# Will this change to a Trainium2 kernel pass its check?

The kernel runs 3 model parts in a row (loftr, citri, dsdec) on the 8 cores of one Trainium2 chip. It is written with Tile and Bass and kept as a source tree under src/, which a build step joins into one file. The check builds it, runs it in the instruction-level simulator with the race detector on, and compares the outputs with a reference. The source before the change passes.

## The change

~~~diff
--- a/src/citri/down.py
+++ b/src/citri/down.py
@@ -3,7 +3,7 @@
 from src.citri.plan import WDOWN
 from src.common import stream
 from src.common.gemm import block, product
-from src.common.ops import AF, OP, spread
+from src.common.ops import AF, OP
 W, BANK = 14, 5
 def begin(k, n):
     a = k.a
@@ -43,15 +43,6 @@
         nc.scalar.wait_ge(k.pe, n.pe + i + 1)
         nc.scalar.activation(out=a.psend[:, o, :], in_=out, func=AF.Identity, bias=a.vc2[:, at:at + 1]).then_inc(k.act, 1)
     return n._replace(pe=n.pe + len(blocks), act=n.act + len(blocks))
-def rest(k, n):
-    pool, a = k.nc.gpsimd, k.a
-    pool.wait_ge(k.dve, n.dve)
-    pool.wait_ge(k.pair.parts, HALF)
-    pool.tensor_tensor(a.yT[:], a.precv[:], spread(a.gl[:, 2, :], 2, 128), OP.mult).then_inc(k.pool, 1)
-    pool.wait_ge(k.pool, n.pool + 1)
-    z = a.yT[:].rearrange("p (h b) t -> p h b t", h=2)
-    pool.tensor_tensor(z, z, spread(a.y0o[:], 1, 2), OP.add).then_inc(k.pool, 1)
-    return n._replace(pool=n.pool + 2)
 def own(k, n, blocks):
     for o in blocks:
         ins = product(k, k.a.f32(6 + o // 4)[:, o % 4 * 128:o % 4 * 128 + 128], ((block(k.a.wdown, i, o), k.a.hid2[:, i, 0, 0:128]) for i in range(8)))
@@ -59,11 +50,20 @@
             ins.then_inc(k.pe, 1)
             n = n._replace(pe=n.pe + 1)
     return n
-def gated(k, n, pe, pool):
+def scaled(k, n, pe):
+    for o in range(8):
+        k.nc.scalar.wait_ge(k.pe, pe - 1 + o // 4)
+        k.nc.scalar.mul(k.a.yT[:, o, :], k.a.f32(6 + o // 4)[:, o % 4 * 128:o % 4 * 128 + 128], k.a.gl[:, 2, o:o + 1]).then_inc(k.act, 1)
+    return n._replace(act=n.act + 8)
+def gated(k, n, act):
     nc, a = k.nc, k.a
-    nc.vector.wait_ge(k.pool, pool)
+    nc.vector.wait_ge(k.pair.parts, HALF)
     for o in range(8):
-        nc.vector.wait_ge(k.pe, pe - 1 + o // 4)
-        nc.vector.scalar_tensor_tensor(a.y1T[:, o, :], a.f32(6 + o // 4)[:, o % 4 * 128:o % 4 * 128 + 128], a.gl[:, 2, o:o + 1], a.yT[:, o, :], OP.mult, OP.add).then_inc(k.dve, 1)
-    return n._replace(dve=n.dve + 8)
+        nc.vector.scalar_tensor_tensor(a.y1T[:, o, :], a.precv[:, o, :], a.gl[:, 2, o:o + 1], a.y0o[:, o % 4, :], OP.mult, OP.add).then_inc(k.dve, 1)
+    nc.vector.wait_ge(k.act, act)
+    for h in range(2):
+        s = slice(4 * h, 4 * h + 4)
+        nc.vector.wait_ge(k.dve, n.dve + 4 * h + 4)
+        nc.vector.tensor_tensor(a.y1T[:, s, :], a.y1T[:, s, :], a.yT[:, s, :], OP.add).then_inc(k.dve, 1)
+    return n._replace(dve=n.dve + 10)
 
--- a/src/citri/out.py
+++ b/src/citri/out.py
@@ -1,7 +1,7 @@
 def turn(k, n, dve, mark):
     nc, a = k.nc, k.a
     for b in range(8):
-        nc.tensor.wait_ge(k.dve, dve - 7 + b)
+        nc.tensor.wait_ge(k.dve, dve - 1 + b // 4)
         ins = nc.tensor.transpose(a.bf(6)[:, b * 128:b * 128 + 128], a.y1T[:, b, :], a.ident[:])
     ins.then_inc(k.pe, 1)
     nc.scalar.wait_ge(k.pe, n.pe + 1)
--- a/src/citri/plan.py
+++ b/src/citri/plan.py
@@ -1,8 +1,8 @@
-WUP, WDOWN, WSQ, WEX = 4, 6, 7, 8
+WUP, WDOWN, WSQ, WEX = 11, 13, 14, 15
 DENSE = (
-    "ones10 vc2 diag wup wdown wsq wex vr3 vc3 csb cs turn ub mu2 c2 c2q rs3 gb2 hid2 pat wq3 qs qpad whose "
+    "ones10 vc2 diag wup wdown wsq wex vr3 vc3 csb cs turn ub mu2 c2 c2q rs3 gb2 hid2 pat wq3 rot lat2 lat3 lat4 lat5 latT2 qs qpad whose "
 )
 PAIR = (
-    "ident brow pat y0o gb2 h3p psend vc2 wup wdown wsq ysb wgate wupg wuk wukT wkv lat0 lat1 lat2 lat3 lat4 lat5 rot latT0 latT1 "
+    "ident brow pat y0o gb2 h3p psend vc2 wdown wsq ysb wuk wukT wkv lat3 lat4 lat5 latT3 latT4 latT5 "
 )
 
--- a/src/common/arena.py
+++ b/src/common/arena.py
@@ -47,18 +47,18 @@
 ]
 W1 = [("wk", [128, 4, 512], BF), ("wv", [128, 4, 512], BF), ("wq", [128, 4, 512], BF), ("wo", [128, 4, 512], BF)]
 W1B = [("wdown", [128, 8, 1024], BF)]
+W1C = [("wupg", [128, 16, 384], BF)]
 W2 = [("wmup", [128, 4, 1024], BF), ("wmdown", [128, 8, 512], BF)]
 W2B = [("wgate", [128, 16, 384], BF), ("hidall", [128, 8, 144], BF), ("fall", [128, 8, 96], BF)]
 W3 = [("wup", [128, 8, 1024], BF)]
 W3B = [(f"wuv{b}", [128, 2048], BF) for b in range(4)]
-W4 = [("wupg", [128, 16, 384], BF)]
+W4 = [(f"latT{b}", [128, 4, 512], BF) for b in range(3)]
 DIAG = [("diag", [128, 8, 11, 128], BF)]
-DIAGB = [(f"latT{b}", [128, 4, 512], BF) for b in range(6)]
-OWN = [("wq3", [128, 16, 384], BF), ("wsq", [128, 8, 128], BF), ("wex", [128, 1024], BF), *((f"lat{b}", [128, 4, 512], BF) for b in range(6)),
+DIAGB = [("wq3", [128, 16, 384], BF), ("wo3", [128, 16, 256], BF)]
+DIAGC = [("wdown3", [128, 24, 256], BF)]
+OWN = [*((f"latT{b}", [128, 4, 512], BF) for b in range(3, 6)), ("wsq", [128, 8, 128], BF), ("wex", [128, 1024], BF), *((f"lat{b}", [128, 4, 512], BF) for b in range(6)),
        ("rot", [128, 6, 4, 64], BF),
        ("wkv", [128, 16, 72], BF), ("wuk", [128, 4, 2, 128], BF), ("wukT", [128, 2, 512], BF)]
-LATE = [("wdown3", [128, 24, 256], BF)]
-LATE2 = [("wo3", [128, 16, 256], BF)]
 def plan():
     spots, marks = {}, {}
     def put(mark, base, items, room=None):
@@ -75,15 +75,16 @@
     put("act3b", c, ACT3B, 12832)
     e = put("w1", d, W1)
     put("w1b", d, W1B, e - d)
+    put("w1c", d, W1C, e - d)
     f = put("w2", e, W2)
     put("w2b", e, W2B, f - e)
     h = put("w3", f, W3)
     put("w3b", f, W3B, h - f)
     f = put("w4", h, W4)
-    g = max(put("diag", f, DIAG), put("diagb", f, DIAGB))
+    g = put("diag", f, DIAG)
+    put("diagb", f, DIAGB, g - f)
+    put("diagc", f, DIAGC, 12288)
     put("own", g, OWN)
-    put("late", g, LATE, 12288)
-    put("late2", spots["rot"][0], LATE2, 9472)
     return spots, marks
 class Arena:
     def __init__(self, nc):
--- a/src/common/exchange.py
+++ b/src/common/exchange.py
@@ -1,7 +1,9 @@
 from src.common.cores import CHIP_ARMS, engines, target
 EVERY = [list(range(8))]
-def broadcast(tc, *moves):
+def broadcast(tc, *moves, before=None):
     with tc.collective(replica_groups=EVERY, shared_outs=[dst for dst, _, _ in moves], sems=len(moves)) as cc:
+        if before:
+            before()
         incs = [cc.remote_dma_broadcast_einops(dst, src, remote_sem=recv, **pattern) for (dst, src, pattern), recv in zip(moves, cc.sems)]
         for (dst, _, _), recv, inc in zip(moves, cc.sems, incs):
             cc.wait_inc(recv, inc, acquire=[dst])
--- a/src/dsdec/cache.py
+++ b/src/dsdec/cache.py
@@ -13,7 +13,7 @@
         for h in range(2):
             k.nc.tensor.wait_ge(*((k.dve, dve) if h else (k.act, act)))
             if h == 0:
-                stream.wait(k.nc.tensor, k, LAT + first + i)
+                stream.wait(k.nc.tensor, k, LAT[first + i])
             cols = [slice(128 * (2 * h + c), 128 * (2 * h + c) + 128) for c in range(2)]
             transposes.turn(k, pair[h], ((k.a.lat[first + i][:, j, cols[c]], c * 512 + j * 128) for c in range(2) for j in range(4))).then_inc(k.pe, 1)
     return n._replace(pe=n.pe + 2 * len(banks))
--- a/src/dsdec/load.py
+++ b/src/dsdec/load.py
@@ -4,18 +4,17 @@
     return tile[:, :, 0:352], k.ins["dsdec_w_" + name].rearrange("(b p) c -> p b c", p=128), ()
 def values(k, b):
     return k.a.wuv[b][:], k.ins["dsdec_w_uv"].rearrange("(b p) h e -> p b (h e)", p=128)[:, b], ()
-def second(k):
-    a, ins = k.a, k.ins
-    return [(a.wq3[:], ins["dsdec_w_q"].rearrange("(b p) c -> p b c", p=128), ()), (a.wuk[:], ins["dsdec_w_uk"].rearrange("(b p) h e -> p b h e", p=128), ()),
-            *(cache(k, b) for b in range(2))]
-def rest(k):
-    return [*(cache(k, b) for b in range(2, 6)), (k.a.rot[:], k.ins["dsdec_rot_past"].rearrange("b (p j) c -> p b j c", p=128), ())]
+def keys(k):
+    return k.a.wuk[:], k.ins["dsdec_w_uk"].rearrange("(b p) h e -> p b h e", p=128), ()
+def second(k, conv):
+    return [(k.a.wq3[:], k.ins["dsdec_w_q"].rearrange("(b p) c -> p b c", p=128), ((k.pe, conv),)),
+            (k.a.rot[:], k.ins["dsdec_rot_past"].rearrange("b (p j) c -> p b j c", p=128), ())]
 def latent(k):
     k.nc.sync.dma_start(out=k.a.wkv[:], in_=k.ins["dsdec_w_kv"].rearrange("(b p) c -> p b c", p=128)).then_inc(k.small.latent, 16)
 def third(k):
-    return [columns_of(k, k.a.wgate, "gate"), columns_of(k, k.a.wupg, "up")]
+    return [*(values(k, b) for b in range(4)), columns_of(k, k.a.wgate, "gate")]
 def fourth(k):
-    return [*(values(k, b) for b in range(4)), (k.a.wo3[:], k.ins["dsdec_w_o"].rearrange("(b p) c -> p b c", p=128), ())]
+    return [(k.a.wo3[:], k.ins["dsdec_w_o"].rearrange("(b p) c -> p b c", p=128), ()), columns_of(k, k.a.wupg, "up")]
 def sixth(k):
     w = k.ins["dsdec_w_down"].rearrange("(r i) c -> i r c", r=8)
     t = k.a.wdown3[:].rearrange("p (r o) c -> p r o c", o=3)
--- a/src/dsdec/plan.py
+++ b/src/dsdec/plan.py
@@ -1,11 +1,10 @@
-WQ, WUK, LAT, ROT, WGATE, WUP, WUV, WO, WDOWN = 9, 10, 11, 17, 18, 19, 20, 24, 25
+LAT, WUK, WQ, ROT, WUV, WGATE, WO, WUP, WDOWN = (1, 2, 3, 5, 6, 7), 8, 16, 17, 18, 22, 23, 24, 25
 GATE = (
-    "ident eps e2r sq sqb vc2 gl wex x3f x3 x3q xg vc3 r3 r3c ones10 wq3 wkv qn qr turn wukT rot rotT lat2 lat3 lat4 lat5 latT2 latT3 latT4 latT5 wgate wupg "
-    "wdown hid2 precv yT y0o y1T "
+    "ident eps e2r sq sqb vc2 gl wex x3f x3 x3q xg vc3 r3 r3c ones10 wq3 wkv qn qr turn wukT rot rotT wuv0 wuv1 wuv2 wuv3 wgate wdown hid2 precv yT y0o y1T "
 )
 ATTEND = (
     "ones5 ident eps qall qpad kvall latn lsq gc krt turn latT0 latT1 latT2 latT3 latT4 latT5 rotT newT P smx dg PT whose pn PTn lat0 lat1 lat2 lat3 lat4 lat5 ctxT wuv0 wuv1 wuv2 "
-    "wuv3 wo3 fall "
+    "wuv3 wo3 wupg fall "
 )
 PROJECT = (
     "ones5 wo3 mixall "
--- a/src/dsdec/query.py
+++ b/src/dsdec/query.py
@@ -57,7 +57,7 @@
     nc.vector.wait_ge(k.pe, n.pe + 2)
     nc.vector.tensor_copy(qs[0:64, 8:10], a.f32(0)[0:64, 0:96].rearrange("p (i s b) -> p i s b", i=2, s=8)).then_inc(mark, 1)
     return n._replace(pe=n.pe + 2)
-def scatter(k):
+def scatter(k, before):
     exchange.broadcast(k.tc, (k.a.kvall[:], k.a.kvs[:], dict(rearrange="R (S b) c -> S b R c")),
-                       (k.a.qall[:].rearrange("p r i b -> p r (i b)"), k.a.qs[:].rearrange("p s i b -> p (s i b)"), dict(rearrange="R p (S f) -> S p R f")))
+                       (k.a.qall[:].rearrange("p r i b -> p r (i b)"), k.a.qs[:].rearrange("p s i b -> p (s i b)"), dict(rearrange="R p (S f) -> S p R f")), before=before)
 
--- a/src/dsdec/vectors.py
+++ b/src/dsdec/vectors.py
@@ -35,8 +35,7 @@
         for i in range(3):
             k.nc.vector.memset(a.whose[32 * i:32 * i + 32, t, 3 * t + i:3 * t + i + 1], 1.0).then_inc(k.dve, 1)
     return n._replace(dve=n.dve + 7, pool=n.pool + 2)
-def pads(k, n):
-    for t in (k.a.wgate, k.a.wupg):
-        k.nc.gpsimd.memset(t[:, :, 352:384], 0.0).then_inc(k.pool, 1)
-    return n._replace(pool=n.pool + 2)
+def pad(k, n, w):
+    k.nc.gpsimd.memset(w[:, :, 352:384], 0.0).then_inc(k.pool, 1)
+    return n._replace(pool=n.pool + 1)
 
--- a/src/loftr/load.py
+++ b/src/loftr/load.py
@@ -1,6 +1,7 @@
 import concourse.bass as bass
 from src.citri import load as citri
 from src.common import consts, stream
+from src.dsdec import load as cache
 from src.dsdec import vectors as dsdec
 from src.loftr.plan import WQ
 def weights(k, *names):
@@ -28,7 +29,7 @@
     bias(sp, k.small.loftr, 3, "b_o")
     consts.rows(sp, k.small.loftr, a.vr1b, [ins["loftr_" + v] for v in ("g_m", "b_m", "b_mup", "b_mdown")])
     sp.wait_ge(k.small.values, 32)
-    stream.run(k, WQ, weights(k, "w_q", "w_o"))
+    stream.run(k, WQ, [*weights(k, "w_q"), *(cache.cache(k, b) for b in range(2))])
     citri.vectors(k)
     dsdec.vectors(k)
 def columns(k, n):
--- a/src/loftr/plan.py
+++ b/src/loftr/plan.py
@@ -1,7 +1,7 @@
-WQ, WO, WMUP, WMDOWN = range(4)
+WQ, WO, WMUP, WMDOWN = 0, 4, 9, 10
 STATE = (
-    "ident ones5 ones10 ones11 e0 eps edge x vr1 vr1b brow vc1 xh st1 mv1 rs1 hT neg ek kk vv qT sn sd wk wv wq wo vr2 vr2b vc2 gl vr3 "
-    "gc csb "
+    "ident ones5 ones10 ones11 e0 eps edge x vr1 vr1b brow vc1 xh st1 mv1 rs1 hT neg ek kk vv qT sn sd wk wv wq vr2 vr2b vc2 gl vr3 "
+    "gc csb lat0 lat1 latT0 latT1 "
 )
 DENSE = (
     "ident e0 eps edge sall sn sd qT neg mixT x brow wo x1b ones5 mu1 c1 c1q rs2 h2 gb1 vc1 wmup hid1 wmdown y0c y0o "
--- a/src/schedule.py
+++ b/src/schedule.py
@@ -28,23 +28,28 @@
         n = kv.activate(k, n, p.pe)
         n = kv.state(k, n, k.mark.state)
         n = query.project(k, n)
+        n = cache.latents(k, n, 0, ((2, 3, 0), (6, 7, 0)))
         n = load2.taps(k, n)
         n = load2.columns(k, n)
         n = load.columns(k, n)
         n = consts.means(k, n)
         n = state.blank(k, n)
-        consts.warm(k, 3, 24)
         close(k, n, "state")
     return n
 def second(k, n):
     a = k.a
-    with section(k, "dense", "0123", plan1.DENSE + plan2.DENSE, ("h3", 1, "h3 wuk lat0 lat1", "4567"), ("y0r", 3, "y0r")):
+    with section(k, "dense", "0123", plan1.DENSE + plan2.DENSE, ("h3", 1, "h3 wuk", "4567"), ("y0r", 3, "y0r")):
         stream.behind(k, 1)
         n = vectors.columns(k, n)
         n = mlp.bias(k, n)
         n = norm2.bias(k, n)
         n = conv.diagonals(k, n, range(8))
         n = down.begin(k, n)
+        stream.run(k, plan3.LAT[2], [load3.cache(k, 2)])
+        stream.run(k, plan1.WO, load.weights(k, "w_o"))
+        stream.run(k, plan3.LAT[3], [*(load3.cache(k, b) for b in range(3, 6)), load3.keys(k)])
+        n = cache.latents(k, n, 2, ((1, 6, 0),))
+        consts.warm(k, 5, 16)
         n = state.total(k, n)
         n = query.mix(k, n)
         n = o = oproj.run(k, n)
@@ -62,18 +67,17 @@
         k.nc.vector.wait_ge(k.dve, n.dve)
         k.nc.vector.nop().then_inc(k.mark.h3, 1)
         n = u = up.run(k, n, True)
-        stream.run(k, plan3.WQ, load3.second(k))
+        stream.run(k, plan3.WQ, load3.second(k, c))
         close(k, n, "dense")
     k.tc.no_sync_barrier()
     return n, [u.act - 3 + b for b in range(4)]
 def half(k, n, free):
-    with section(k, "pair", "0123", plan2.PAIR, ("gate", 3, "e2s hid2", "4567")):
+    with section(k, "pair", "0123", plan2.PAIR, ("gate", 3, "e2s hid2 wup wgate", "4567")):
         stream.behind(k, 2)
         load3.latent(k)
-        stream.run(k, plan3.LAT + 2, load3.rest(k))
-        n = vectors.pads(k, n)
+        n = vectors.pad(k, n, k.a.wgate)
         n = cache.keys(k, n, 4)
-        n = cache.latents(k, n, 0, ((6, 7, 0), (6, 7, 1)))
+        n = cache.latents(k, n, 3, ((6, 7, 0), (5, 4, 0), (6, 7, 1)))
         before = n.act
         n = up.run(k, n, False, free, down.rows(k, n, before))
         n = n._replace(pe=n.pe + 1)
@@ -88,32 +92,28 @@
     a = k.a
     with section(k, "gate", "01234567", plan3.GATE, ("kvs", 1, "kvs"), ("qs", 2, "qs"), ("y1r", 1, "y1r")):
         stream.behind(k, 3)
-        stream.run(k, plan3.WGATE, load3.third(k))
+        stream.run(k, plan3.WUV, load3.third(k))
         n = down.own(k, n, range(6))
         n = gate.excite(k, n)
-        pool = down.rest(k, n).pool
         n = w = down.own(k, n, range(6, 8))
         n = gate.forward(k, n)
         n = f = query3.norm(k, n)
-        n = q = query3.project(k, n, f, k.mark.kvs)
+        n = h = down.scaled(k, n, w.pe)
+        n = query3.project(k, n, f, k.mark.kvs)
         n = query3.absorb(k, n, k.mark.qs)
         k.nc.tensor.wait_ge(k.mark.qs, 2)
-        n = g = down.gated(k, n._replace(pool=pool), w.pe, pool)
-        n = r = cache.rotary(k, n, (1, 2, 3))
-        n = s = cache.latents(k, n, 2, ((4, 5, 0),))
-        spots = ((0, 1, 0, r.dve - 1), (2, 3, r.act, r.dve))
-        before = n.pe
-        n = cache.copied(k, cache.turned(k, n, 3, spots), 3, spots, before)
-        n = cache.latents(k, n, 5, ((4, 5, 0),))
+        n = g = down.gated(k, n, h.act)
+        n = cache.rotary(k, n, (1, 2, 3))
         n = out2.turn(k, n, g.dve, k.mark.y1r)
         close(k, n, "gate")
     return n
 def fourth(k, n):
     with section(k, "attend", "0123456", plan3.ATTEND, ("mixs", 1, "mixs")):
         stream.behind(k, 4)
-        stream.run(k, plan3.WUV, load3.fourth(k))
+        stream.run(k, plan3.WO, load3.fourth(k))
         n = p = scores.pack(k, n)
         n = final.blank(k, n)
+        n = vectors.pad(k, n, k.a.wupg)
         k.nc.tensor.wait_ge(k.act, p.act)
         k.nc.tensor.wait_ge(k.dve, p.dve)
         n = u = scores.past(k, n, 0, range(5))
@@ -153,8 +153,9 @@
     gate.gather(k)
     stream.release(k)
     pair.parts(k, n)
-    n = third(k, n)
-    query3.scatter(k)
+    got = []
+    query3.scatter(k, lambda: got.append(third(k, n)))
+    (n,) = got
     stream.release(k)
     with solo(k, "rows1", k.y1[:, :], a.y1r[:]):
         rows.send(k, out2.places(k, k.y1), k.far.y1, k.sent.y1)
~~~

## Review

The diff moves latent work, weight queues and the scatter body in src/schedule.py. From those hunks: in what order do the sections, stream.run queues and stream.behind stand before the change?

~~~text
$ cat -n src/schedule.py | sed -n '1,80p'
1	from src.citri import conv, down, gate, pair, up
2	from src.citri import load as load2
3	from src.citri import norm as norm2
4	from src.citri import out as out2
5	from src.citri import plan as plan2
6	from src.common import consts, rows, stream
7	from src.common.kernel import START
8	from src.common.sections import close, section, solo
9	from src.dsdec import cache, context, final, latent, scores, vectors, weights
10	from src.dsdec import down as down3
11	from src.dsdec import load as load3
12	from src.dsdec import mlp as mlp3
13	from src.dsdec import oproj as oproj3
14	from src.dsdec import plan as plan3
15	from src.dsdec import query as query3
16	from src.loftr import kv, load, mlp, norm, oproj, out, query, state
17	from src.loftr import plan as plan1
18	def first(k):
19	    with section(k, "state", "01234567", plan1.STATE, ("state", 4, "ssend")):
20	        load.start(k)
21	        n = consts.fixed(k, START)
22	        k.nc.tensor.wait_ge(k.dve, 1)
23	        consts.warm(k, 3, 60)
24	        n, ready = norm.run(k, n)
25	        n = p = kv.project(k, n, ready)
26	        consts.warm(k, 5, 12)
27	        n = kv.counts(k, n)
28	        n = kv.activate(k, n, p.pe)
29	        n = kv.state(k, n, k.mark.state)
30	        n = query.project(k, n)
31	        n = load2.taps(k, n)
32	        n = load2.columns(k, n)
33	        n = load.columns(k, n)
34	        n = consts.means(k, n)
35	        n = state.blank(k, n)
36	        consts.warm(k, 3, 24)
37	        close(k, n, "state")
38	    return n
39	def second(k, n):
40	    a = k.a
41	    with section(k, "dense", "0123", plan1.DENSE + plan2.DENSE, ("h3", 1, "h3 wuk lat0 lat1", "4567"), ("y0r", 3, "y0r")):
42	        stream.behind(k, 1)
43	        n = vectors.columns(k, n)
44	        n = mlp.bias(k, n)
45	        n = norm2.bias(k, n)
46	        n = conv.diagonals(k, n, range(8))
47	        n = down.begin(k, n)
48	        n = state.total(k, n)
49	        n = query.mix(k, n)
50	        n = o = oproj.run(k, n)
51	        n = mlp.norm(k, n)
52	        n = mlp.up(k, n)
53	        n = vectors.turn(k, n)
54	        n = mlp.down(k, n)
55	        stream.run(k, plan1.WMUP, load.weights(k, "w_mup", "w_mdown"))
56	        stream.run(k, plan2.WUP, load2.second(k, o.pe))
57	        n, ready = conv.edges(k, n)
58	        n = conv.run(k, n, ready, lambda n: out.copy(k, out.turn(k, n), n.pe + 1, k.mark.y0r))
59	        c = n.pe
60	        n = vectors.blank(k, n)
61	        n = norm2.run(k, n, c)
62	        k.nc.vector.wait_ge(k.dve, n.dve)
63	        k.nc.vector.nop().then_inc(k.mark.h3, 1)
64	        n = u = up.run(k, n, True)
65	        stream.run(k, plan3.WQ, load3.second(k))
66	        close(k, n, "dense")
67	    k.tc.no_sync_barrier()
68	    return n, [u.act - 3 + b for b in range(4)]
69	def half(k, n, free):
70	    with section(k, "pair", "0123", plan2.PAIR, ("gate", 3, "e2s hid2", "4567")):
71	        stream.behind(k, 2)
72	        load3.latent(k)
73	        stream.run(k, plan3.LAT + 2, load3.rest(k))
74	        n = vectors.pads(k, n)
75	        n = cache.keys(k, n, 4)
76	        n = cache.latents(k, n, 0, ((6, 7, 0), (6, 7, 1)))
77	        before = n.act
78	        n = up.run(k, n, False, free, down.rows(k, n, before))
79	        n = n._replace(pe=n.pe + 1)
80	        n = gate.sums(k, n, k.mark.gate)
~~~

The diff re-places latT, wupg, wq3, wo3 and wdown3 in src/common/arena.py. From that hunk: what base and size does each group get, and which tiles share bytes?

~~~text
$ cat -n src/common/arena.py | sed -n '1,80p'
1	from src.common.ops import BF, F32
2	BASE, END = 16640, 229344
3	BANKS = 8
4	def lay(base, *items):
5	    out = {}
6	    for name, shape, dtype in items:
7	        size = 4 if dtype == F32 else 2
8	        for n in shape[1:]:
9	            size *= n
10	        out[name] = (base, shape, dtype)
11	        base += -(-size // 32) * 32
12	    return out, base
13	CONST = [
14	    ("ident", [128, 128], BF), ("ones5", [128, 128], BF), ("ones10", [128, 128], BF), ("ones11", [128, 128], BF),
15	    ("e0", [128, 182], BF), ("edge", [128, 4], F32), ("eps", [128, 4], F32), ("brow", [128, 4, 512], BF),
16	    ("vr1", [8, 128], BF), ("vr1b", [20, 128], BF), ("vc1", [128, 28], F32), ("vr2", [88, 128], BF), ("vr2b", [57, 128], BF), ("vc2", [128, 145], F32),
17	    ("vr3", [32, 128], BF), ("vc3", [128, 32], F32), ("turn", [64, 64], BF), ("gc", [6, 512], BF),
18	    ("whose", [96, 2, 6], BF), ("cs", [64, 2], F32), ("csb", [64, 2], BF),
19	]
20	ACT1 = [
21	    ("x", [128, 2, 512], BF), ("xh", [128, 2, 512], BF), ("st1", [128, 2, 6], F32), ("mv1", [128, 2, 2], F32), ("rs1", [128, 2], F32),
22	    ("hT", [128, 4, 182], BF), ("neg", [128, 2, 512], F32), ("ek", [128, 2, 512], BF), ("kk", [128, 2, 512], BF), ("vv", [128, 2, 4, 129], BF),
23	    ("ssend", [128, 4, 65], BF), ("sall", [128, 8, 260], BF), ("sn", [128, 4, 128], BF), ("sd", [128, 4, 128], BF),
24	    ("qT", [128, 4, 182], BF), ("mixT", [128, 4, 182], BF), ("x1b", [128, 4, 182], BF), ("c1", [128, 4, 182], BF), ("c1q", [128, 4, 182], BF),
25	    ("mu1", [128, 182], F32), ("rs2", [128, 182], F32), ("h2", [128, 4, 183], BF), ("gb1", [128, 8], F32), ("hid1", [128, 8, 182], BF),
26	]
27	KEEP = [("y0c", [128, 4, 182], BF), ("y0o", [128, 4, 128], BF), ("y0r", [128, 2, 512], BF)]
28	ACT2 = [
29	    ("ub", [128, 8, 128], BF), ("c2", [128, 8, 128], BF), ("c2q", [128, 8, 128], BF), ("mu2", [128, 128], F32), ("rs3", [128, 128], F32),
30	    ("h3", [128, 8, 129], BF), ("gb2", [128, 8], F32), ("h3p", [128, 8, 129], BF),
31	    ("hid2", [128, 8, 2, 132], BF), ("pat", [128, 14], BF), ("precv", [128, 8, 128], BF), ("yT", [128, 8, 128], BF), ("ysb", [128, 8], BF),
32	    ("e2s", [128, 121], BF), ("e2r", [128, 8, 121], BF), ("sq", [128, 4], F32), ("sqb", [128, 1], BF), ("gl", [128, 3, 8], F32),
33	    ("y1T", [128, 8, 128], BF), ("y1r", [128, 1024], BF),
34	]
35	ACT3 = [
36	    ("x3f", [128, 8, 48], F32), ("x3", [128, 8, 48], BF), ("x3q", [128, 8, 48], BF), ("xg", [128, 16, 48], BF), ("r3", [128, 48], F32), ("r3c", [48, 1], F32),
37	    ("qn", [128, 2, 48], BF), ("qr", [64, 2, 48], BF), ("qs", [128, 8, 10, 6], BF), ("qall", [128, 8, 10, 6], BF), ("qpad", [128, 5, 6, 32], BF),
38	    ("kvs", [48, 72], BF), ("kvall", [6, 8, 72], BF), ("latn", [6, 576], BF), ("lsq", [6, 4], F32), ("krt", [64, 6], BF),
39	    ("newT", [128, 5, 6], BF), ("P", [96, 2, 512], BF), ("smx", [96, 2, 8], F32), ("dg", [96, 2, 96], BF), ("PT", [128, 2, 4, 96], BF), ("pn", [96, 2, 6], BF), ("PTn", [6, 2, 96], BF), ("ctxT", [128, 4, 96], BF),
40	    ("y2T", [128, 16, 48], BF), *((f"y2r{q}", [48, 512], BF) for q in range(4)), ("rotT", [64, 6, 512], BF),
41	]
42	PSEND = [("psend", [128, 8, 128], BF)]
43	ACT3B = [
44	    ("mixs", [128, 16, 6], BF), ("mixall", [128, 8, 96], BF), ("os", [128, 2, 48], BF), ("oall", [128, 8, 96], BF),
45	    ("xn", [128, 16, 48], F32), ("xnq", [128, 16, 48], BF), ("xg2", [128, 16, 48], BF), ("r4", [128, 48], F32),
46	    ("gt", [128, 3, 48], F32), ("tt", [128, 3, 48], F32), ("ut", [128, 3, 48], F32), ("hid3", [128, 3, 48], BF), ("fs", [128, 96], BF),
47	]
48	W1 = [("wk", [128, 4, 512], BF), ("wv", [128, 4, 512], BF), ("wq", [128, 4, 512], BF), ("wo", [128, 4, 512], BF)]
49	W1B = [("wdown", [128, 8, 1024], BF)]
50	W2 = [("wmup", [128, 4, 1024], BF), ("wmdown", [128, 8, 512], BF)]
51	W2B = [("wgate", [128, 16, 384], BF), ("hidall", [128, 8, 144], BF), ("fall", [128, 8, 96], BF)]
52	W3 = [("wup", [128, 8, 1024], BF)]
53	W3B = [(f"wuv{b}", [128, 2048], BF) for b in range(4)]
54	W4 = [("wupg", [128, 16, 384], BF)]
55	DIAG = [("diag", [128, 8, 11, 128], BF)]
56	DIAGB = [(f"latT{b}", [128, 4, 512], BF) for b in range(6)]
57	OWN = [("wq3", [128, 16, 384], BF), ("wsq", [128, 8, 128], BF), ("wex", [128, 1024], BF), *((f"lat{b}", [128, 4, 512], BF) for b in range(6)),
58	       ("rot", [128, 6, 4, 64], BF),
59	       ("wkv", [128, 16, 72], BF), ("wuk", [128, 4, 2, 128], BF), ("wukT", [128, 2, 512], BF)]
60	LATE = [("wdown3", [128, 24, 256], BF)]
61	LATE2 = [("wo3", [128, 16, 256], BF)]
62	def plan():
63	    spots, marks = {}, {}
64	    def put(mark, base, items, room=None):
65	        got, end = lay(base, *items)
66	        assert room is None or end <= base + room, (mark, end - base, room)
67	        spots.update(got)
68	        marks[mark] = end
69	        return end
70	    a = put("const", BASE, CONST)
71	    b = max(put("act1", a, ACT1), put("act3", a, ACT3))
72	    c = put("keep", b, KEEP)
73	    d = put("act2", c, ACT2)
74	    put("psend", spots["c2"][0], PSEND, 2048)
75	    put("act3b", c, ACT3B, 12832)
76	    e = put("w1", d, W1)
77	    put("w1b", d, W1B, e - d)
78	    f = put("w2", e, W2)
79	    put("w2b", e, W2B, f - e)
80	    h = put("w3", f, W3)
~~~

The sections of second() and half() name banks 0123 and, under a ready mark, 4567, and arena line 54-59 groups get new neighbours. Possible hazards: banks 1, 5, 6 in dense; wq3 over diag; wupg over wdown; wuv over wup; latents counts. From the cache.latents hunks: which waits guard banks and copies?

~~~text
$ cat -n src/dsdec/cache.py | sed -n '1,75p'
1	from src.common import stream
2	from src.dsdec.plan import LAT, ROT, WUK
3	from src.common import transposes
4	def keys(k, n, bank):
5	    nc, a = k.nc, k.a
6	    stream.wait(nc.tensor, k, WUK)
7	    transposes.turn(k, bank, ((a.wuk[:, c, h, :], h * 512 + c * 128) for h in range(2) for c in range(4))).then_inc(k.pe, 1)
8	    nc.vector.wait_ge(k.pe, n.pe + 1)
9	    nc.vector.tensor_copy(a.wukT[:].rearrange("p h c -> p (h c)"), a.bf(bank)).then_inc(k.dve, 1)
10	    return n._replace(pe=n.pe + 1, dve=n.dve + 1)
11	def turned(k, n, first, banks):
12	    for i, (*pair, act, dve) in enumerate(banks):
13	        for h in range(2):
14	            k.nc.tensor.wait_ge(*((k.dve, dve) if h else (k.act, act)))
15	            if h == 0:
16	                stream.wait(k.nc.tensor, k, LAT + first + i)
17	            cols = [slice(128 * (2 * h + c), 128 * (2 * h + c) + 128) for c in range(2)]
18	            transposes.turn(k, pair[h], ((k.a.lat[first + i][:, j, cols[c]], c * 512 + j * 128) for c in range(2) for j in range(4))).then_inc(k.pe, 1)
19	    return n._replace(pe=n.pe + 2 * len(banks))
20	def copied(k, n, first, banks, pe):
21	    nc = k.nc
22	    for i, (*pair, _, _) in enumerate(banks):
23	        for h, (engine, copy, sem) in enumerate(((nc.scalar, nc.scalar.copy, k.act), (nc.vector, nc.vector.tensor_copy, k.dve))):
24	            engine.wait_ge(k.pe, pe + 2 * i + h + 1)
25	            copy(k.a.latT[first + i][:, 2 * h:2 * h + 2, :].rearrange("p c s -> p (c s)"), k.a.bf(pair[h])).then_inc(sem, 1)
26	    return n._replace(act=n.act + len(banks), dve=n.dve + len(banks))
27	def latents(k, n, first, banks):
28	    banks = [(x, y, n.act + left, n.dve + left) for x, y, left in banks]
29	    return copied(k, turned(k, n, first, banks), first, banks, n.pe)
30	def rotary(k, n, banks):
31	    nc, a = k.nc, k.a
32	    stream.wait(nc.tensor, k, ROT)
33	    for i in range(3):
34	        bank = a.bf(banks[i])
35	        transposes.turn(k, banks[i], ((a.rot[:, 2 * i + b, j, :], b * 512 + j * 128) for b in range(2) for j in range(4))).then_inc(k.pe, 1)
36	        engine, copy, sem = ((nc.scalar, nc.scalar.copy, k.act) if i == 1 else (nc.vector, nc.vector.tensor_copy, k.dve))
37	        engine.wait_ge(k.pe, n.pe + i + 1)
38	        copy(a.rotT[:, 2 * i:2 * i + 2, :].rearrange("p b s -> p (b s)"), bank[0:64, :]).then_inc(sem, 1)
39	    return n._replace(pe=n.pe + 3, act=n.act + 1, dve=n.dve + 2)
~~~

The final put lines stay in the diff only. From stream.run, stream.behind, section, close and warm in schedule.py: where in src/common are they defined?

~~~text
$ grep -rnE '^def |^    def |^class ' src/common
src/common/cores.py:6:def target(arm, rank):
src/common/cores.py:9:def engines(arm, rank=0):
src/common/cores.py:11:def arrivals(count):
src/common/arena.py:4:def lay(base, *items):
src/common/arena.py:62:def plan():
src/common/arena.py:64:    def put(mark, base, items, room=None):
src/common/arena.py:88:class Arena:
src/common/arena.py:89:    def __init__(self, nc):
src/common/arena.py:98:    def pick(self, names, banks=""):
src/common/arena.py:100:    def f32(self, i):
src/common/arena.py:102:    def bf(self, i):
src/common/sections.py:2:def section(k, name, banks, names, *ready):
src/common/sections.py:5:def solo(k, mark, *tensors):
src/common/sections.py:7:def close(k, n, name):
src/common/gemm.py:1:def product(k, out, pieces, start=True, stop=True, shared=False):
src/common/gemm.py:8:def block(w, i, o, size=128):
src/common/stream.py:2:def run(k, first, loads):
src/common/stream.py:10:def landed(k, i):
src/common/stream.py:12:def wait(engine, k, i):
src/common/stream.py:14:def release(k):
src/common/stream.py:18:def behind(k, i):
src/common/rows.py:3:def keep(k, places, own):
src/common/rows.py:6:def send(k, places, far, sent, ready=(), ends=()):
src/common/rows.py:18:def landed(k, every, far, count, own, mark):
src/common/rows.py:24:def store(k, every, out, send=None):
src/common/consts.py:7:def fixed(k, n):
src/common/consts.py:18:def means(k, n):
src/common/consts.py:22:def warm(k, bank, count):
src/common/consts.py:25:def edges(k, engine, pid):
src/common/consts.py:35:def rows(engine, sem, tile, vectors):
src/common/consts.py:41:def turn(k, n, rows, count, bank, out):
src/common/transposes.py:1:def turn(k, bank, pieces):
src/common/ops.py:6:def spread(ap, dim, n):
src/common/exchange.py:3:def broadcast(tc, *moves):
src/common/exchange.py:10:def to_partner(k, ready, dst, src, there, credit=None):
src/common/softmax.py:2:def maximum(k, n, src, stats, scale, pe):
src/common/softmax.py:9:def powers(k, n, src, out, stats, scale, dve):
src/common/softmax.py:14:def late(k, n, src, stats, scale, pe, dve):
src/common/softmax.py:23:def factors(k, n, stats, act, scaled):
src/common/norms.py:3:def mean(k, n, ones, bank, width, rounded, mu):
(45 lines in all)
~~~

The cache.py lines show that bank guards are counts of k.act and k.dve, and the common listing pointed to stream, sections and consts. From stream.run and section in the diff: what do their bodies wait on?

~~~text
$ grep -rnE '^(    |def).*(k\.(tc|sync|scalar)|stream|inc|wait|yield|sem|landed|queue|room|base|matmul|transpose|flag)' src/common
src/common/arena.py:4:def lay(base, *items):
src/common/arena.py:10:        out[name] = (base, shape, dtype)
src/common/arena.py:11:        base += -(-size // 32) * 32
src/common/arena.py:12:    return out, base
src/common/arena.py:64:    def put(mark, base, items, room=None):
src/common/arena.py:65:        got, end = lay(base, *items)
src/common/arena.py:66:        assert room is None or end <= base + room, (mark, end - base, room)
src/common/arena.py:91:        0 and print({k: v - BASE for k, v in marks.items()}, "room", END - BASE)
src/common/sections.py:4:    return k.tc.tile_critical(name=name, done=done)
src/common/sections.py:6:    return k.tc.tile_critical(name=mark, done={(getattr(k.mark, mark), 1): list(tensors)})
src/common/sections.py:8:    for engine, sem, count in ((k.nc.tensor, k.pe, n.pe), (k.nc.scalar, k.act, n.act), (k.nc.vector, k.dve, n.dve), (k.nc.gpsimd, k.pool, n.pool)):
src/common/sections.py:9:        engine.wait_ge(sem, count)
src/common/sections.py:10:        engine.nop().then_inc(getattr(k.fin, name), 1)
src/common/gemm.py:3:    for i, (w, x, *waits) in enumerate(pieces):
src/common/gemm.py:4:        for sem, value in waits:
src/common/gemm.py:5:            k.nc.tensor.wait_ge(sem, value)
src/common/gemm.py:6:        ins = k.nc.tensor.matmul(out, w, x, start=start and i == 0, stop=stop and i == len(pieces) - 1, skip_group_check=shared)
src/common/stream.py:6:            sp.wait_ge(k.ring[i % RING], 16 * (i // RING))
src/common/stream.py:7:        for sem, value in credits:
src/common/stream.py:8:            sp.wait_ge(sem, value)
src/common/stream.py:9:        sp.dma_start(out=out, in_=src).then_inc(k.ring[i % RING], 16)
src/common/stream.py:10:def landed(k, i):
src/common/stream.py:12:def wait(engine, k, i):
src/common/stream.py:13:    engine.wait_ge(*landed(k, i))
src/common/stream.py:15:    k.tc.no_sync_barrier()
src/common/stream.py:16:    k.nc.gpsimd.nop().then_inc(k.go, 1)
src/common/stream.py:17:    k.tc.no_sync_barrier()
src/common/stream.py:19:    k.nc.sync.wait_ge(k.go, i)
src/common/rows.py:5:        k.nc.sync.dma_start(out=dst, in_=src).then_inc(own, 16)
src/common/rows.py:11:            for sem, value in ready:
src/common/rows.py:12:                pool.wait_ge(sem, value)
src/common/rows.py:14:                pool.remote_dma(dst, src, remote_sem=far, local_sem=sent, **target(arm, 0))
src/common/rows.py:15:            pool.nop().then_inc(far, arrivals(len(places[rank])))
src/common/rows.py:16:            for sem, count in ends:
src/common/rows.py:17:                pool.wait_ge(sem, engines(arm) * count)
src/common/rows.py:18:def landed(k, every, far, count, own, mark):
src/common/rows.py:21:    for sem, value in ((far, arrivals(count)), own):
src/common/rows.py:22:        sp.wait_ge(sem, value)
src/common/rows.py:23:    sp.nop().then_inc(mark, 1)
src/common/rows.py:28:        k.tc.add_manual_dep(store.ins, send.ins.name, order, reason="behind the send")
(104 lines in all)
~~~

The common listing gave stream.py eighteen or more lines with run, wait, release and behind. From stream.run in the changed hunks: on which engine does each load stand, what semaphore per index does it increment, and what do behind and release order?

~~~text
$ cat -n src/common/stream.py | sed -n '1,40p'
1	from src.common.kernel import RING
2	def run(k, first, loads):
3	    sp = k.nc.sync
4	    for i, (out, src, credits) in enumerate(loads, first):
5	        if i >= RING:
6	            sp.wait_ge(k.ring[i % RING], 16 * (i // RING))
7	        for sem, value in credits:
8	            sp.wait_ge(sem, value)
9	        sp.dma_start(out=out, in_=src).then_inc(k.ring[i % RING], 16)
10	def landed(k, i):
11	    return k.ring[i % RING], 16 * (i // RING + 1)
12	def wait(engine, k, i):
13	    engine.wait_ge(*landed(k, i))
14	def release(k):
15	    k.tc.no_sync_barrier()
16	    k.nc.gpsimd.nop().then_inc(k.go, 1)
17	    k.tc.no_sync_barrier()
18	def behind(k, i):
19	    k.nc.sync.wait_ge(k.go, i)
~~~

The bodies show that stream.run issues on the sync queue over ring slots i % RING, and a section is a tile_critical with a done map. The scatter hunk now runs third() inside tc.collective. Where do the libraries define collective and tile_critical, and what do they say on nesting?

~~~text
$ grep -rnE 'def (collective|tile_critical|no_sync_barrier|wait_inc|remote_dma_broadcast_einops|_?enter_?critical|_?exit_?critical)|shared_outs|in_critical|_critical\b.*(assert|nest)|nested' lib/concourse
(library or docs, not printed)
~~~

The body of section was shown only in part; it raises the question of what pair's gate mark covers for wup and wgate. Starting from the names mark.gate, up.run, warm and the changed tiles: which lines in src read or write wup, wgate, and increment the gate mark?

~~~text
$ grep -rnE 'a\.wup\b|wgate|wupg|mark\.gate|, mark\)|then_inc\(mark|RING|a\.wuk\b|a\.wo\b|a\.yT|a\.precv|y0o\b.*\(|consts\.(turn|warm)|hid2\[' src
src/citri/down.py:21:            ins = nc.tensor.matmul(out[o], block(a.wdown, i, o), a.hid2[:, i, :, NEXT.start:SUM + 1:2], start=False, stop=i == 7, skip_group_check=True)
src/citri/down.py:41:        product(k, out, ((block(a.wdown, i, o), a.hid2[:, i, 1, 0:128]) for i in range(8))).then_inc(k.pe, 1)
src/citri/down.py:50:    pool.tensor_tensor(a.yT[:], a.precv[:], spread(a.gl[:, 2, :], 2, 128), OP.mult).then_inc(k.pool, 1)
src/citri/down.py:52:    z = a.yT[:].rearrange("p (h b) t -> p h b t", h=2)
src/citri/down.py:53:    pool.tensor_tensor(z, z, spread(a.y0o[:], 1, 2), OP.add).then_inc(k.pool, 1)
src/citri/down.py:57:        ins = product(k, k.a.f32(6 + o // 4)[:, o % 4 * 128:o % 4 * 128 + 128], ((block(k.a.wdown, i, o), k.a.hid2[:, i, 0, 0:128]) for i in range(8)))
src/citri/down.py:67:        nc.vector.scalar_tensor_tensor(a.y1T[:, o, :], a.f32(6 + o // 4)[:, o % 4 * 128:o % 4 * 128 + 128], a.gl[:, 2, o:o + 1], a.yT[:, o, :], OP.mult, OP.add).then_inc(k.dve, 1)
src/citri/norm.py:11:    consts.warm(k, 2, 8)
src/citri/norm.py:15:    consts.warm(k, 6, 24)
src/citri/norm.py:20:    consts.warm(k, 6, 18)
src/citri/gate.py:8:def sums(k, n, mark):
src/citri/gate.py:12:    nc.gpsimd.tensor_copy(a.e2s[:, X].rearrange("p (b c) -> p b c", b=4), a.y0o[:, :, NEXT]).then_inc(mark, 1)
src/citri/gate.py:16:    nc.vector.tensor_copy(a.e2s[:, ROWS].rearrange("p (b j c) -> p b j c", b=8, j=2), y[:, :, :, 0:6]).then_inc(mark, 1)
src/citri/gate.py:18:def squeeze(k, n, mark):
src/citri/gate.py:25:    nc.vector.tensor_copy(a.e2s[:, SQ:SQ + 1], out).then_inc(mark, 1)
src/citri/plan.py:6:    "ident brow pat y0o gb2 h3p psend vc2 wup wdown wsq ysb wgate wupg wuk wukT wkv lat0 lat1 lat2 lat3 lat4 lat5 rot latT0 latT1 "
src/citri/conv.py:20:        nc.gpsimd.tensor_copy(a.y0o[:, :, at:at + m], a.y0c[:, :, first:first + m]).then_inc(k.pool, 1)
src/citri/up.py:17:        product(k, out[:, 0:width], ((block(a.wup, b, o), x[:, i, 0:width], *ready[i]) for i, b in enumerate(ORDER))).then_inc(k.pe, 1)
src/citri/up.py:25:            nc.scalar.activation(out=a.hid2[:, o, j, 0:128], in_=out[:, 0:128], func=AF.Gelu_apprx_tanh, bias=a.gb2[:, o:o + 1],
src/citri/up.py:26:                                 accum_out=a.hid2[:, o, j, SUM:SUM + 1]).then_inc(k.act, 1)
src/citri/load.py:5:    return [*((a.wup[:, 4 * i:4 * i + 4, :], up[:, 4 * i:4 * i + 4, :], ()) for i in range(2)), (a.wdown[:], down, ((k.pe, o),)),
src/citri/load.py:13:    return consts.turn(k, n, k.a.vr2, 88, 7, k.a.vc2[:, 0:88])
src/citri/load.py:16:    n = consts.turn(k, n, k.a.vr2b, 49, 2, k.a.vc2[:, 88:137])
src/citri/out.py:1:def turn(k, n, dve, mark):
src/citri/out.py:8:    nc.scalar.copy(a.y1r[:], a.bf(6)).then_inc(mark, 1)
src/citri/pair.py:10:    with solo(k, "parts", k.a.psend[:], k.a.precv[:]):
src/citri/pair.py:11:        exchange.to_partner(k, ((k.pair.credit, HALF), (k.act, n.act)), k.a.precv[:], k.a.psend[:], k.pair.parts)
src/schedule.py:23:        consts.warm(k, 3, 60)
src/schedule.py:26:        consts.warm(k, 5, 12)
src/schedule.py:36:        consts.warm(k, 3, 24)
src/schedule.py:80:        n = gate.sums(k, n, k.mark.gate)
src/schedule.py:83:        n = gate.squeeze(k, n, k.mark.gate)
src/schedule.py:137:        consts.warm(k, 3, 24)
src/schedule.py:175:        consts.warm(k, 3, 32)
src/schedule.py:184:        consts.warm(k, 6, 24)
src/schedule.py:192:        consts.warm(k, 1, 30)
src/common/arena.py:27:KEEP = [("y0c", [128, 4, 182], BF), ("y0o", [128, 4, 128], BF), ("y0r", [128, 2, 512], BF)]
src/common/arena.py:51:W2B = [("wgate", [128, 16, 384], BF), ("hidall", [128, 8, 144], BF), ("fall", [128, 8, 96], BF)]
src/common/arena.py:54:W4 = [("wupg", [128, 16, 384], BF)]
src/common/sections.py:6:    return k.tc.tile_critical(name=mark, done={(getattr(k.mark, mark), 1): list(tensors)})
(82 lines in all)
~~~

Whether third() may be nested in tc.collective stays open. The grep over src showed citri/load.py line 13 calling consts.turn on bank 7, just after the new latents fill banks 2, 3, 6 and 7 in first(). Does consts.turn wait for bank readers, and what does warm write?

~~~text
$ cat -n src/common/consts.py | sed -n '7,50p'
7	def fixed(k, n):
8	    nc, a = k.nc, k.a
9	    for t, v in ((a.ones5[:], 1 / 512), (a.brow[:], 0.0), (a.e0[:], 0.0)):
10	        nc.vector.memset(t, v).then_inc(k.dve, 1)
11	    nc.vector.wait_ge(k.dve, n.dve + 3)
12	    for t, v in ((a.e0[0:1, :], 1.0), *((a.eps[:, i:i + 1], v) for i, v in enumerate((EPS, EPS_MIX, EPS_MIX * SMALL, math.log(SMALL))))):
13	        nc.vector.memset(t, v).then_inc(k.dve, 1)
14	    nc.gpsimd.memset(a.ident[:], 0.0).then_inc(k.pool, 1)
15	    nc.gpsimd.wait_ge(k.pool, n.pool + 1)
16	    nc.gpsimd.affine_select(out=a.ident[:], in_=a.ident[:], compare_op=OP.not_equal, fill=1.0, base=0, pattern=[[-1, 128]], channel_multiplier=1).then_inc(k.pool, 1)
17	    return n._replace(dve=n.dve + 8, pool=n.pool + 2)
18	def means(k, n):
19	    for t, v in ((k.a.ones10[:], 1 / 1024), (k.a.ones11[:], 1 / 2048)):
20	        k.nc.vector.memset(t, v).then_inc(k.dve, 1)
21	    return n._replace(dve=n.dve + 2)
22	def warm(k, bank, count):
23	    for i in range(count):
24	        k.nc.tensor.matmul(k.a.f32(bank)[:, 0:128], k.a.ones5[:], k.a.ones5[:], start=True, stop=True)
25	def edges(k, engine, pid):
26	    table = np.ones((8, 128, 4), np.float32)
27	    own = np.zeros(256, np.float32)
28	    for first, count, before, after in ROWS:
29	        own[first + before:first + count - after] = 1
30	    table[:, :, 0], table[:, :, 1] = own[:128], own[128:]
31	    table[0, :, 2] = 0
32	    table[7, :, 3] = 0
33	    masks = k.nc.inline_tensor(table, name="masks")
34	    engine.dma_start(out=k.a.edge[:], in_=masks[bass.ds(pid, 1), :, :].rearrange("o p f -> (o p) f")).then_inc(k.small.edge, 16)
35	def rows(engine, sem, tile, vectors):
36	    at = 0
37	    for v in vectors:
38	        flat = v.rearrange("(r c) -> r c", c=128) if len(v.shape) == 1 else v.rearrange("j (b c) -> (j b) c", c=128)
39	        engine.dma_start(out=tile[at:at + flat.shape[0], :], in_=flat).then_inc(sem, 16)
40	        at += flat.shape[0]
41	def turn(k, n, rows, count, bank, out):
42	    nc, a = k.nc, k.a
43	    transposes.turn(k, bank, ((rows[0:count, :], 0),)).then_inc(k.pe, 1)
44	    nc.scalar.wait_ge(k.pe, n.pe + 1)
45	    nc.scalar.activation(out=out, in_=a.bf(bank)[:, 0:count], func=AF.Copy).then_inc(k.act, 1)
46	    return n._replace(pe=n.pe + 1, act=n.act + 1)
~~~

In consts.py, turn (lines 41-46) puts no wait for earlier readers of the bank before its transpose, and warm (lines 22-24) puts none either. The new latents end with scalar copying bank 6 and vector copying bank 7; in their first pair scalar copies bank 2. Do taps and columns in src/citri/load.py wait for those readers before lines 13 and 16?

~~~text
$ cat -n src/citri/load.py | sed -n '1,22p'
1	from src.common import consts
2	def second(k, o):
3	    a, ins = k.a, k.ins
4	    up, down = (ins[f"citri_w_{v}0"].rearrange("(b p) c -> p b c", p=128) for v in ("up", "down"))
5	    return [*((a.wup[:, 4 * i:4 * i + 4, :], up[:, 4 * i:4 * i + 4, :], ()) for i in range(2)), (a.wdown[:], down, ((k.pe, o),)),
6	            (a.wsq[:], ins["citri_w_sq0"].rearrange("(b p) c -> p b c", p=128), ()), (a.wex[:], ins["citri_w_ex0"][:, :], ())]
7	def vectors(k):
8	    consts.rows(k.nc.sync, k.small.taps, k.a.vr2, [k.ins["citri_taps0"]])
9	    consts.rows(k.nc.sync, k.small.citri, k.a.vr2b, [k.ins["citri_" + v] for v in ("g_a0", "b_a0", "b_up0", "b_down0", "b_sq0", "b_ex0", "ls0")])
10	def taps(k, n):
11	    k.nc.tensor.wait_ge(k.small.taps, 16)
12	    k.nc.tensor.wait_ge(k.act, n.act)
13	    return consts.turn(k, n, k.a.vr2, 88, 7, k.a.vc2[:, 0:88])
14	def columns(k, n):
15	    k.nc.tensor.wait_ge(k.small.citri, 112)
16	    n = consts.turn(k, n, k.a.vr2b, 49, 2, k.a.vc2[:, 88:137])
17	    k.nc.scalar.wait_ge(k.act, n.act)
18	    k.nc.scalar.mul(k.a.gl[:, 0, :], k.a.vc2[:, 129:137], 0.5).then_inc(k.act, 1)
19	    return n._replace(act=n.act + 1)
~~~

Lines 11-12 of citri/load.py wait for small.taps and k.act only, so they do not cover the k.dve copy of bank 7 in cache.py lines 23-25. What remains to close that route is transposes.turn, which consts.turn line 43 calls: does it hold any wait on k.dve?

~~~text
$ cat -n src/common/transposes.py | sed -n '1,20p'
1	def turn(k, bank, pieces):
2	    for src, at in pieces:
3	        n, m = src.shape
4	        ins = k.nc.tensor.transpose(k.a.bf(bank)[0:m, at:at + n], src, k.a.ident[0:n, 0:n])
5	    return ins
~~~

transposes.py lines 1-5 hold no wait, so nothing shown orders the vector copy of bank 7 before the vr2 transpose. A build refusal would come first, and the nesting of third() in tc.collective is open. Within custom_comms, do library kernels open tile_critical inside a collective block?

~~~text
$ grep -rnE 'with .*tile_critical|with (self\.)?tc\.collective\(' lib/concourse/kernels/custom_comms
(library or docs, not printed)
~~~

The last grep did not settle whether third() may be nested; that stays open. The bank 7 hazard is decided by printed lines. Which outcome does the check report, and does it name bank 7 in the state section?

## Verdict

1. The change puts cache.latents(0, ((2,3,0),(6,7,0))) in first(), directly before load2.taps.
2. cache.py lines 22-25: scalar copies banks 2 and 6, counted on k.act; vector copies banks 3 and 7, counted on k.dve. The last transposes on tensor fill bank 7, and vector reads it into latT1.
3. citri/load.py lines 10-13: taps makes tensor wait for small.taps and k.act >= n.act, then turns vr2 into bank 7. consts.py line 43 and transposes.py lines 1-5 add no wait. The k.act count covers the scalar copy of bank 6, not the vector copy of bank 7.
4. Before the change, query.project stood ahead of taps, where no such copy of bank 7 was in flight. Now a tensor write and a vector read of bank 7 have no order: this hazard likely fires. Bank 2 in columns is covered by the k.act wait.
5. Memory: by arena lines 48-61 and the diff, wq3 and wo3 take 20480 of diag's 22528 bytes, wdown3 12288; wq3 gets a wait on conv's k.pe. No overflow found.
6. In the printed hunks the first ring indices of the queues rise in issue order, and the highest constant in the plans is dsdec's WDOWN = 25; no gap found.
7. Open: third() nested in tc.collective, a possible refusal; the gate mark's cover of wup and wgate; banks 1, 5 and 6 in dense. Item 4 weighs most: likely a data race.

Forecast: data race.

## The check

~~~text
tile_stack_loftr_citri_dsdec.py: 49 modules, 1616 lines
E   concourse.bass_interp.WorkerRaceCondition: Worker process crashed during simulation: 1 (exit code 1), 2 (exit code 1), 3 (exit code 1), 4 (exit code 1), 5 (exit code 1), 6 (exit code 1), 7 (exit code 1), 8 (exit code 1)
E   Worker 1 raised bass_rust.PsumBankConflict: PSUM bank conflict (core 0): DVE READ(bank7) and the earlier PE WRITE(bank7) both use PSUM bank 7, partitions 0-31, and nothing orders them: the earlier instruction is PE instruction #188 and engine DVE is only synchronized with PE instructions through #187. Two engines may not access one 2048-byte PSUM bank within the same 32-partition quadrant at the same time, reads included and whether or not their bytes overlap (here partitions 0-127 on PE and 0-127 on DVE): the bank is one single-ported RAM per partition and the hardware does not arbitrate. On trn2 the NEFF runs to completion and NRT reports TRAINIUM_NC_ERROR_TYPE_PSUM_COLLISION (NRT_EXEC_COMPLETED_WITH_ERR, code 1004), a colliding read can return corrupted data and a colliding Activation or DVE write is mostly dropped; measured for every pairing of a PE write, an Activation read or write and a DVE read or write in one block, clean across quadrants and across banks. Order the two with a semaphore wait, or put them on different banks. (neuron-cc's scheduler fences such pairs, in a 
E   Prior Instruction I-606 :  PE Matmult wait:S[at_act]>=19 out=[dt.bfloat16@bank7_set:[[1024, 128], [1, 88]]] in=[dt.bfloat16@timed_kernel/ident_94_set:[[128, 88], [1, 88]], dt.bfloat16@timed_kernel/vr2_105_set:[[128, 88], [1, 128]]] start_tensor_calc=True stop_tensor_calc=True is_transpose=True tile_size=(128, 128) tile_position=(0, 0)  update:S[at_pe]++1 layer=timed_kernel
E   Current Instruction I-603 : DVE TensorCopy wait:S[at_pe]>=15 out=[dt.bfloat16@timed_kernel/latT1_223_set+1024:[[2048, 128], [1, 1024]]] in=[dt.bfloat16@bank7_set:[[1024, 128], [1, 1024]]]  update:S[at_dve]++1 layer=timed_kernel
E   Prior WRITE AP: PhysicalAccessPattern(ap=[[1024, 128], [1, 88]], offset=0, dtype=dt.bfloat16, dynamic_ap_info=None, memref='bank7', memsetref='bank7_set', shape_register=None, bass_ap=None)
E   Current READ AP: PhysicalAccessPattern(ap=[[1024, 128], [1, 1024]], offset=0, dtype=dt.bfloat16, dynamic_ap_info=None, memref='bank7', memsetref='bank7_set', shape_register=None, bass_ap=None)
E   Prior Instruction Traceback:
E     File "test_sim_stack_loftr_citri_dsdec.py", line 1161, in test_tile_stack_loftr_citri_dsdec
E       _rtest()
E     File "test_sim_stack_loftr_citri_dsdec.py", line 867, in test_tile_stack_loftr_citri_dsdec
E       _ret = tile_stack_loftr_citri_dsdec_kernel(tc, ins, outs)
E     File "src/main.py:9, in tile_stack_loftr_citri_dsdec_kernel
E       schedule__run(common_kernel__Kernel(tc, ins, outs))
E     File "src/schedule.py:142, in schedule__run
E       n = schedule__first(k)
E     File "src/schedule.py:32, in schedule__first
E       n = citri_load__taps(k, n)
E     File "src/citri/load.py:13, in citri_load__taps
E       return common_consts__turn(k, n, k.a.vr2, 88, 7, k.a.vc2[:, 0:88])
E     File "src/common/consts.py:43, in common_consts__turn
E       common_transposes__turn(k, bank, ((rows[0:count, :], 0),)).then_inc(k.pe, 1)
E     File "src/common/transposes.py:4, in common_transposes__turn
E       ins = k.nc.tensor.transpose(k.a.bf(bank)[0:m, at:at + n], src, k.a.ident[0:n, 0:n])
E   Current Instruction Traceback:
E     File "test_sim_stack_loftr_citri_dsdec.py", line 1161, in test_tile_stack_loftr_citri_dsdec
E       _rtest()
E     File "test_sim_stack_loftr_citri_dsdec.py", line 867, in test_tile_stack_loftr_citri_dsdec
E       _ret = tile_stack_loftr_citri_dsdec_kernel(tc, ins, outs)
E     File "src/main.py:9, in tile_stack_loftr_citri_dsdec_kernel
E       schedule__run(common_kernel__Kernel(tc, ins, outs))
E     File "src/schedule.py:142, in schedule__run
E       n = schedule__first(k)
E     File "src/schedule.py:31, in schedule__first
E       n = dsdec_cache__latents(k, n, 0, ((2, 3, 0), (6, 7, 0)))
E     File "src/dsdec/cache.py:29, in dsdec_cache__latents
E       return dsdec_cache__copied(k, dsdec_cache__turned(k, n, first, banks), first, banks, n.pe)
E     File "src/dsdec/cache.py:25, in dsdec_cache__copied
E       copy(k.a.latT[first + i][:, 2 * h:2 * h + 2, :].rearrange("p c s -> p (c s)"), k.a.bf(pair[h])).then_inc(sem, 1)
E   (The other workers' errors are in this exception's `raised`, and on stderr.)
1 failed
~~~

## Finding the cause

The result names bank 7 in first(): the PE transpose from taps at src/citri/load.py line 13 against the DVE copy of latT1. The same pattern may recur after the dense latents on banks 1 and 6. Which lines in src/loftr use a numbered bank, and which waits stand beside them?

~~~text
$ grep -rnE '^def |a\.(f32|bf)\(|consts\.turn|tensor\.wait_ge|transposes\.turn' src/loftr
src/loftr/norm.py:6:def stats(k, n, t):
src/loftr/norm.py:17:def rows(k, n, t, act):
src/loftr/norm.py:21:    nc.tensor.wait_ge(k.dve, n.dve + 1)
src/loftr/norm.py:23:        ins = transposes.turn(k, 4 * t + half, ((a.xh[:m, t, b * 128:b * 128 + 128], b % 2 * 128) for b in (2 * half, 2 * half + 1)))
src/loftr/norm.py:26:def blocks(k, n, t, pe):
src/loftr/norm.py:32:        src = a.bf(4 * t + b // 2)[:, b % 2 * 128:b % 2 * 128 + m]
src/loftr/norm.py:40:def run(k, n):
src/loftr/norm.py:43:    nc.tensor.wait_ge(k.small.gains, 32)
src/loftr/norm.py:44:    nc.tensor.wait_ge(k.pool, 2)
src/loftr/norm.py:45:    n = g = consts.turn(k, n, k.a.vr1, 8, 7, k.a.vc1[:, 0:8])
src/loftr/query.py:6:def project(k, n):
src/loftr/query.py:9:    nc.tensor.wait_ge(k.small.loftr, 96)
src/loftr/query.py:12:            out = a.f32(4 + h)[:, (b % 2) * NP:(b % 2) * NP + NP]
src/loftr/query.py:17:        nc.vector.tensor_scalar(a.neg[:, h, 0:2 * NP], a.f32(4 + h)[:, 0:2 * NP], 0.0, None, OP.min).then_inc(k.dve, 1)
src/loftr/query.py:24:        nc.vector.scalar_tensor_tensor(out, a.f32(4 + h)[:, 0:2 * NP], 0.0, ek, OP.max, OP.add).then_inc(k.dve, 1)
src/loftr/query.py:26:def mix(k, n):
src/loftr/query.py:31:                nc.tensor.wait_ge(k.act, n.act - 1 + i)
src/loftr/query.py:32:                nc.tensor.wait_ge(k.dve, n.dve - 1 + i)
src/loftr/query.py:34:                ins = nc.tensor.matmul(a.f32(bank + h)[:, (g % 2) * NP:(g % 2) * NP + NP], w[:, g, :], a.qT[:, g, :], start=True, stop=True)
src/loftr/query.py:38:        nc.scalar.activation(out=den, in_=a.f32(3 + h)[:, 0:2 * NP], func=AF.Ln, scale=SMALL, bias=a.eps[:, 2:3]).then_inc(k.act, 1)
src/loftr/query.py:43:        nc.vector.tensor_tensor(a.mixT[:, 2 * h:2 * h + 2, :].rearrange("p b c -> p (b c)"), a.f32(1 + h)[:, 0:2 * NP], den, OP.mult).then_inc(k.dve, 1)
src/loftr/kv.py:5:def project(k, n, ready):
src/loftr/kv.py:9:            out = a.f32(banks[t])[:m, :]
src/loftr/kv.py:13:def counts(k, n):
src/loftr/kv.py:18:def activate(k, n, pe):
src/loftr/kv.py:20:    keys = [a.f32(KEYS[t])[:m, :] for t, (_, m) in enumerate(TILES)]
src/loftr/kv.py:30:        v = a.f32(VALUES[t])[:m, :].rearrange("p (g c) -> p g c", g=4)
src/loftr/kv.py:36:def state(k, n, mark):
src/loftr/kv.py:38:    nc.tensor.wait_ge(k.dve, n.dve)
src/loftr/kv.py:39:    nc.tensor.wait_ge(k.act, n.act)
src/loftr/kv.py:42:            out = a.f32(h)[:, (g % 2) * 129:(g % 2) * 129 + 129]
src/loftr/kv.py:45:        p = a.f32(h)[:, 0:258].rearrange("p (g c) -> p g c", g=2)
src/loftr/mlp.py:6:def norm(k, n):
src/loftr/mlp.py:8:    half = [a.f32(5 + h)[:, 0:2 * NP].rearrange("p (b c) -> p b c", b=2) for h in range(2)]
src/loftr/mlp.py:15:    nc.tensor.wait_ge(k.act, n.act)
src/loftr/mlp.py:16:    nc.tensor.wait_ge(k.dve, n.dve)
src/loftr/mlp.py:24:def bias(k, n):
src/loftr/mlp.py:28:def up(k, n):
src/loftr/mlp.py:32:        out = a.f32(1 + o % 4)
src/loftr/mlp.py:34:            nc.tensor.wait_ge(k.act, n.act + o - 3)
(60 lines in all)
~~~

query.py lines 31-32 wait for k.act and k.dve at n.act-1 and n.dve-1 before banks 1 to 4, so cover of the dense latents copies depends on how many counts state.total adds after them. Does state.total add at least one to each, and does it touch a bank?

~~~text
$ cat -n src/loftr/state.py | sed -n '1,50p'
1	from src.common import exchange
2	from src.common.ops import AF
3	from src.common.gemm import product
4	def blank(k, n):
5	    k.nc.gpsimd.memset(k.a.sn[:], 0.0).then_inc(k.pool, 1)
6	    k.nc.gpsimd.memset(k.a.sd[:], 0.0).then_inc(k.pool, 1)
7	    return n._replace(pool=n.pool + 2)
8	def gather(k):
9	    exchange.broadcast(k.tc, (k.a.sall[:], k.a.ssend[:].rearrange("p g c -> p (g c)"), exchange.GATHER))
10	def total(k, n):
11	    nc, a = k.nc, k.a
12	    out = a.f32(0)[:, 0:260]
13	    product(k, out, ((a.ident[:], a.sall[:, r, :]) for r in range(8))).then_inc(k.pe, 1)
14	    p = out.rearrange("p (g c) -> p g c", g=4)
15	    nc.scalar.wait_ge(k.pe, n.pe + 1)
16	    nc.vector.wait_ge(k.pe, n.pe + 1)
17	    nc.scalar.activation(out=a.sd[0:64, :, 0:64], in_=p[0:64, :, 64:65].broadcast_to([64, 4, 64]), func=AF.Copy).then_inc(k.act, 1)
18	    nc.vector.tensor_copy(a.sd[64:128, :, 64:128], p[64:128, :, 0:1].broadcast_to([64, 4, 64])).then_inc(k.dve, 1)
19	    nc.scalar.activation(out=a.sn[0:64, :, 0:64], in_=p[0:64, :, 0:64], func=AF.Copy).then_inc(k.act, 1)
20	    nc.vector.tensor_copy(a.sn[64:128, :, 64:128], p[64:128, :, 1:65]).then_inc(k.dve, 1)
21	    return n._replace(pe=n.pe + 1, act=n.act + 2, dve=n.dve + 2)
~~~

state.total line 21 adds two to each of k.act and k.dve, so query.mix at n.act-1 and n.dve-1 follows the dense latents copies. In half() the diff changes latents to banks 6, 7, 5, 4 before up.run. Which banks and waits does src/citri/up.py use there?

~~~text
$ cat -n src/citri/up.py | sed -n '1,32p'
1	from src.citri.config import ORDER, SUM, VEC
2	from src.citri.pair import HALF
3	from src.citri.plan import WUP
4	from src.common import stream
5	from src.common.gemm import block, product
6	from src.common.ops import AF, OP
7	def run(k, n, own, free=(), between=None):
8	    nc, a = k.nc, k.a
9	    x, j, width = (a.h3, 0, 129) if own else (a.h3p, 1, 128)
10	    if not own:
11	        nc.tensor.wait_ge(k.pair.h3, HALF)
12	    for o in range(8):
13	        out = a.f32(o % 4)
14	        if o >= 4 or not own:
15	            nc.tensor.wait_ge(k.act, n.act + o - 3 if o >= 4 else free[o])
16	        ready = [[(k.dve, n.dve - 7 + i), stream.landed(k, WUP + b // 4)] if own and o == 0 else [] for i, b in enumerate(ORDER)]
17	        product(k, out[:, 0:width], ((block(a.wup, b, o), x[:, i, 0:width], *ready[i]) for i, b in enumerate(ORDER))).then_inc(k.pe, 1)
18	        if own:
19	            at = VEC["b_up"] + o
20	            nc.vector.wait_ge(k.pe, n.pe + o + 1)
21	            nc.vector.tensor_tensor(a.gb2[:, o:o + 1], out[:, 128:129], a.vc2[:, at:at + 1], OP.add).then_inc(k.dve, 1)
22	            nc.scalar.wait_ge(k.dve, n.dve + o + 1)
23	        nc.scalar.wait_ge(k.pe, n.pe + o + 1)
24	        with nc.allow_low_precision(reason="sums of 128 positions as operands of PE"):
25	            nc.scalar.activation(out=a.hid2[:, o, j, 0:128], in_=out[:, 0:128], func=AF.Gelu_apprx_tanh, bias=a.gb2[:, o:o + 1],
26	                                 accum_out=a.hid2[:, o, j, SUM:SUM + 1]).then_inc(k.act, 1)
27	        if between:
28	            between(o)
29	    return n._replace(pe=n.pe + 8, act=n.act + 8, dve=n.dve + (8 if own else 0))
~~~

up.py line 13 takes banks 0 to 3 and line 15 waits k.act, so latents on 4 to 7 do not meet it. The remaining user beside it is down.rows, run between its steps. Which banks does src/citri/down.py use, and does it wait for the vector copies of banks 7 and 4?

~~~text
$ cat -n src/citri/down.py | sed -n '7,80p'
7	W, BANK = 14, 5
8	def begin(k, n):
9	    a = k.a
10	    k.nc.gpsimd.memset(a.pat[:, 0:6], 1.0).then_inc(k.pool, 1)
11	    k.nc.gpsimd.memset(a.pat[:, 6:7], 128.0).then_inc(k.pool, 1)
12	    k.nc.gpsimd.memset(a.pat[:, 7:14], 0.0).then_inc(k.pool, 1)
13	    k.nc.sync.dma_start(out=a.brow[0:1, 0:2, :].rearrange("o i c -> o (i c)"), in_=k.ins["citri_b_down0"].rearrange("(o c) -> o c", o=1)).then_inc(k.small.bdown, 16)
14	    return n._replace(pool=n.pool + 3)
15	def rows(k, n, act):
16	    nc, a = k.nc, k.a
17	    out = [a.f32(BANK)[:, o * W:o * W + W] for o in range(8)]
18	    def piece(i):
19	        nc.tensor.wait_ge(k.act, act + i + 1)
20	        for o in range(8):
21	            ins = nc.tensor.matmul(out[o], block(a.wdown, i, o), a.hid2[:, i, :, NEXT.start:SUM + 1:2], start=False, stop=i == 7, skip_group_check=True)
22	        return ins
23	    def between(o):
24	        if o == 0:
25	            stream.wait(nc.tensor, k, WDOWN)
26	            nc.tensor.wait_ge(k.small.bdown, 16)
27	            for i in range(8):
28	                nc.tensor.matmul(out[i], a.brow[:, i // 4, i % 4 * 128:i % 4 * 128 + 128], a.pat[:], start=i == 0, stop=False, skip_group_check=True)
29	        elif o > 1:
30	            piece(o - 2)
31	        if o == 7:
32	            piece(6)
33	            piece(7).then_inc(k.pe, 1)
34	    return between
35	def partial(k, n, blocks, act):
36	    nc, a = k.nc, k.a
37	    for i, o in enumerate(blocks):
38	        out = a.f32(o % 4)[:, 0:128]
39	        if o >= 4:
40	            nc.tensor.wait_ge(k.act, act + o - 3)
41	        product(k, out, ((block(a.wdown, i, o), a.hid2[:, i, 1, 0:128]) for i in range(8))).then_inc(k.pe, 1)
42	        at = VEC["b_down"] + o
43	        nc.scalar.wait_ge(k.pe, n.pe + i + 1)
44	        nc.scalar.activation(out=a.psend[:, o, :], in_=out, func=AF.Identity, bias=a.vc2[:, at:at + 1]).then_inc(k.act, 1)
45	    return n._replace(pe=n.pe + len(blocks), act=n.act + len(blocks))
46	def own(k, n, blocks):
47	    for o in blocks:
48	        ins = product(k, k.a.f32(6 + o // 4)[:, o % 4 * 128:o % 4 * 128 + 128], ((block(k.a.wdown, i, o), k.a.hid2[:, i, 0, 0:128]) for i in range(8)))
49	        if o % 4 == 3:
50	            ins.then_inc(k.pe, 1)
51	            n = n._replace(pe=n.pe + 1)
52	    return n
53	def scaled(k, n, pe):
54	    for o in range(8):
55	        k.nc.scalar.wait_ge(k.pe, pe - 1 + o // 4)
56	        k.nc.scalar.mul(k.a.yT[:, o, :], k.a.f32(6 + o // 4)[:, o % 4 * 128:o % 4 * 128 + 128], k.a.gl[:, 2, o:o + 1]).then_inc(k.act, 1)
57	    return n._replace(act=n.act + 8)
58	def gated(k, n, act):
59	    nc, a = k.nc, k.a
60	    nc.vector.wait_ge(k.pair.parts, HALF)
61	    for o in range(8):
62	        nc.vector.scalar_tensor_tensor(a.y1T[:, o, :], a.precv[:, o, :], a.gl[:, 2, o:o + 1], a.y0o[:, o % 4, :], OP.mult, OP.add).then_inc(k.dve, 1)
63	    nc.vector.wait_ge(k.act, act)
64	    for h in range(2):
65	        s = slice(4 * h, 4 * h + 4)
66	        nc.vector.wait_ge(k.dve, n.dve + 4 * h + 4)
67	        nc.vector.tensor_tensor(a.y1T[:, s, :], a.y1T[:, s, :], a.yT[:, s, :], OP.add).then_inc(k.dve, 1)
68	    return n._replace(dve=n.dve + 10)
~~~

down.py answers: rows uses bank 5, and line 28 writes it with no wait on the scalar copy of bank 5 into latT4; of the copies in latents, the third entry waits for the first two (one on k.act, one on k.dve) and not for the second two. down.scaled also reads gl with only k.pe waits. Who writes gl in src/citri/gate.py, and what orders those writes?

~~~text
$ cat -n src/citri/gate.py | sed -n '8,66p'
8	def sums(k, n, mark):
9	    nc, a = k.nc, k.a
10	    y = a.f32(BANK)[:, 0:8 * W].rearrange("p (b j c) -> p b j c", b=8, j=2)
11	    nc.gpsimd.wait_ge(k.pool, n.pool)
12	    nc.gpsimd.tensor_copy(a.e2s[:, X].rearrange("p (b c) -> p b c", b=4), a.y0o[:, :, NEXT]).then_inc(mark, 1)
13	    nc.vector.wait_ge(k.pe, n.pe)
14	    with nc.allow_low_precision(reason="sums of all positions as operands of PE"):
15	        nc.vector.tensor_reduce(a.ysb[:], y[:, :, :, 6], AX.X, OP.add).then_inc(k.dve, 1)
16	    nc.vector.tensor_copy(a.e2s[:, ROWS].rearrange("p (b j c) -> p b j c", b=8, j=2), y[:, :, :, 0:6]).then_inc(mark, 1)
17	    return n._replace(dve=n.dve + 1)
18	def squeeze(k, n, mark):
19	    nc, a = k.nc, k.a
20	    stream.wait(nc.tensor, k, WSQ)
21	    nc.tensor.wait_ge(k.dve, n.dve)
22	    out = a.f32(4)[:, 0:1]
23	    product(k, out, ((a.wsq[:, i, :], a.ysb[:, i:i + 1]) for i in range(8))).then_inc(k.pe, 1)
24	    nc.vector.wait_ge(k.pe, n.pe + 1)
25	    nc.vector.tensor_copy(a.e2s[:, SQ:SQ + 1], out).then_inc(mark, 1)
26	    return n._replace(pe=n.pe + 1)
27	def gather(k):
28	    exchange.broadcast(k.tc, (k.a.e2r[:], k.a.e2s[:], exchange.GATHER))
29	def excite(k, n):
30	    nc, a = k.nc, k.a
31	    nc.vector.tensor_reduce(a.sq[:, 0:1], a.e2r[:, :, SQ], AX.X, OP.add).then_inc(k.dve, 1)
32	    nc.scalar.wait_ge(k.dve, n.dve + 1)
33	    nc.scalar.activation(out=a.sqb[:], in_=a.sq[:, 0:1], func=AF.Relu, scale=1 / 1024, bias=a.vc2[:, VEC["b_sq"]:VEC["b_sq"] + 1]).then_inc(k.act, 1)
34	    parts = a.e2r[:, :, ROWS].rearrange("p (q h) (b j c) -> p h j b q c", h=2, b=8, j=2)
35	    for h in range(2):
36	        out = a.x3f[:].rearrange("p b (q h c) -> p h b q c", q=4, h=2)[:, h]
37	        nc.vector.tensor_tensor(out, parts[:, h, 0], parts[:, 1 - h, 1], OP.add).then_inc(k.dve, 1)
38	    stream.wait(nc.tensor, k, WEX)
39	    nc.tensor.wait_ge(k.act, n.act + 1)
40	    for o in range(8):
41	        ins = nc.tensor.matmul(a.f32(4)[:, o:o + 1], a.wex[:, o * 128:o * 128 + 128], a.sqb[:], start=True, stop=True)
42	    ins.then_inc(k.pe, 1)
43	    nc.vector.wait_ge(k.pe, n.pe + 1)
44	    nc.vector.tensor_tensor(a.gl[:, 1, :], a.f32(4)[:, 0:8], a.vc2[:, VEC["b_ex"]:VEC["b_ex"] + 8], OP.add).then_inc(k.dve, 1)
45	    nc.scalar.wait_ge(k.dve, n.dve + 4)
46	    nc.scalar.activation(out=a.gl[:, 1, :], in_=a.gl[:, 1, :], func=AF.Tanh, scale=0.5).then_inc(k.act, 1)
47	    nc.scalar.preload_act_table_set("natural_log_exp_and_others")
48	    nc.vector.wait_ge(k.act, n.act + 2)
49	    nc.vector.scalar_tensor_tensor(a.gl[:, 2, :], a.gl[:, 1, :], 1.0, a.gl[:, 0, :], OP.add, OP.mult).then_inc(k.dve, 1)
50	    return n._replace(pe=n.pe + 1, act=n.act + 2, dve=n.dve + 5)
51	def forward(k, n):
52	    nc, a = k.nc, k.a
53	    x = a.e2r[:, :, X].rearrange("p r (b c) -> p b r c", b=4)
54	    t = a.x3f[:].rearrange("p b (r c) -> p b r c", r=8)
55	    out = a.x3[:].rearrange("p b (r c) -> p b r c", r=8)
56	    nc.vector.wait_ge(k.dve, n.dve)
57	    nc.vector.tensor_tensor(a.x3f[:], a.x3f[:], spread(a.gl[:, 2, :], 2, 48), OP.mult).then_inc(k.dve, 1)
58	    nc.vector.wait_ge(k.dve, n.dve + 1)
59	    for h in range(2):
60	        nc.vector.tensor_tensor(out[:, 4 * h:4 * h + 4], t[:, 4 * h:4 * h + 4], x, OP.add).then_inc(k.dve, 1)
61	    return n._replace(dve=n.dve + 3)
~~~

gate.py line 49 writes gl column 2 on vector, and forward line 56 waits for it; sums lines 11-13 wait on pool and pe before the gate mark. The new scaled reads gl on scalar after query3.norm. Do norm and project in src/dsdec/query.py wait on vector first, and which banks do they use?

~~~text
$ cat -n src/dsdec/query.py | sed -n '1,60p'
1	from src.common import exchange, stream
2	from src.common.ops import AF, OP, spread
3	from src.dsdec.config import VEC
4	from src.dsdec.plan import WQ
5	from src.common.gemm import product
6	def norm(k, n):
7	    nc, a = k.nc, k.a
8	    nc.scalar.wait_ge(k.dve, n.dve)
9	    nc.scalar.activation(out=a.x3q[:], in_=a.x3[:], func=AF.Square).then_inc(k.act, 1)
10	    nc.vector.wait_ge(k.dve, n.dve)
11	    for i in range(2):
12	        g = a.vc3[:, VEC["g_a"] + 8 * i:VEC["g_a"] + 8 * i + 8]
13	        nc.vector.tensor_tensor(a.xg[:, 8 * i:8 * i + 8, :], a.x3[:], spread(g, 2, 48), OP.mult).then_inc(k.dve, 1)
14	    nc.tensor.wait_ge(k.act, n.act + 1)
15	    product(k, a.f32(5)[:, 0:48], ((a.ones10[:], a.x3q[:, b, :]) for b in range(8))).then_inc(k.pe, 1)
16	    product(k, a.f32(0)[0:48, 0:1], ((a.x3q[:, b, :], a.ones10[:, 0:1]) for b in range(8))).then_inc(k.pe, 1)
17	    for i, (out, src, m) in enumerate(((a.r3[:], a.f32(5)[:, 0:48], 128), (a.r3c[:], a.f32(0)[0:48, 0:1], 48))):
18	        nc.scalar.wait_ge(k.pe, n.pe + i + 1)
19	        nc.scalar.activation(out=out, in_=src, func=AF.Ln, bias=a.eps[:m, 1:2]).then_inc(k.act, 1)
20	        nc.scalar.wait_ge(k.act, n.act + 2 * i + 2)
21	        nc.scalar.activation(out=out, in_=out, func=AF.Exp, scale=-0.5).then_inc(k.act, 1)
22	    return n._replace(pe=n.pe + 2, act=n.act + 5, dve=n.dve + 2)
23	def project(k, n, factor, mark):
24	    nc, a = k.nc, k.a
25	    q, r, kv = a.f32(1)[:, 0:96], a.f32(2)[0:64, 0:96], a.f32(3)[0:48, 0:72]
26	    stream.wait(nc.tensor, k, WQ)
27	    for out, at, m in ((q, 0, 128), (r, 128, 64)):
28	        for h in range(2):
29	            c = slice(h * 192 + at, h * 192 + at + m)
30	            ready = [[(k.dve, factor.dve - 1 + i // 8)] if i % 8 == 0 else [] for i in range(16)]
31	            ins = product(k, out[:, h * 48:h * 48 + 48], ((a.wq3[:, i, c], a.xg[:, i, :], *ready[i]) for i in range(16)))
32	        ins.then_inc(k.pe, 1)
33	    nc.tensor.wait_ge(k.small.latent, 16)
34	    product(k, kv, ((a.xg[:, i, :], a.wkv[:, i, :]) for i in range(16))).then_inc(k.pe, 1)
35	    nc.vector.wait_ge(k.act, factor.act - 2)
36	    for i, (out, src, m) in enumerate(((a.qn, q, 128), (a.qr, r, 64))):
37	        nc.vector.wait_ge(k.pe, n.pe + i + 1)
38	        nc.vector.tensor_tensor(out[:], src.rearrange("p (h t) -> p h t", h=2), spread(a.r3[0:m, :], 1, 2), OP.mult).then_inc(k.dve, 1)
39	    nc.scalar.wait_ge(k.act, factor.act)
40	    nc.scalar.wait_ge(k.pe, n.pe + 3)
41	    nc.scalar.activation(out=a.kvs[:], in_=kv, func=AF.Copy, scale=a.r3c[:, 0:1]).then_inc(mark, 1)
42	    return n._replace(pe=n.pe + 3, dve=n.dve + 2)
43	def absorb(k, n, mark):
44	    nc, a = k.nc, k.a
45	    nc.tensor.wait_ge(k.act, n.act)
46	    nc.tensor.wait_ge(k.dve, n.dve - 1)
47	    for c in range(4):
48	        for h in range(2):
49	            at = (2 * c + h) * 48
50	            ins = nc.tensor.matmul(a.f32(5)[:, at:at + 48], a.wukT[:, h, c * 128:c * 128 + 128], a.qn[:, h, :], start=True, stop=True)
51	    ins.then_inc(k.pe, 1)
52	    nc.tensor.wait_ge(k.dve, n.dve)
53	    nc.tensor.matmul(a.f32(0)[0:64, 0:96], a.turn[:], a.qr[:].rearrange("p h t -> p (h t)"), start=True, stop=True).then_inc(k.pe, 1)
54	    nc.scalar.wait_ge(k.pe, n.pe + 1)
55	    qs = a.qs[:].rearrange("p s i b -> p i s b")
56	    nc.scalar.copy(qs[:, 0:8], a.f32(5)[:, 0:384].rearrange("p (i s b) -> p i s b", i=8, s=8)).then_inc(mark, 1)
57	    nc.vector.wait_ge(k.pe, n.pe + 2)
58	    nc.vector.tensor_copy(qs[0:64, 8:10], a.f32(0)[0:64, 0:96].rearrange("p (i s b) -> p i s b", i=2, s=8)).then_inc(mark, 1)
59	    return n._replace(pe=n.pe + 2)
60	def scatter(k, before):
~~~

query.py line 8 makes scalar wait for vector, so scaled reads gl in order; lines 25, 50 and 53 use banks 1, 2, 3, 5 and 0, not 6 or 7. The patch should close the bank 7 conflict and the like gap on bank 5. Does the check then pass, or does it name another pair?

The message names PE instruction #188, the vr2 transpose into bank 7 at src/citri/load.py line 13, against the DVE copy of bank 7 into latT1 (src/dsdec/cache.py line 25). Tensor waited there for small.taps and k.act >= n.act (19) only, while that copy counts on k.dve. The change set it off by placing cache.latents with bank pair (6, 7) before load2.taps at src/schedule.py line 31. A like gap, not in the message, follows in half(): the scalar copy of bank 5 into latT4 is second on k.act, the third latents entry waits for the first only, and src/citri/down.py line 28 then writes bank 5 with no wait for that copy (lines 25-26 wait for WDOWN and small.bdown). Raising that entry from 1 to 2 orders both.

~~~diff
--- a/src/citri/load.py
+++ b/src/citri/load.py
@@ -10,6 +10,7 @@
 def taps(k, n):
     k.nc.tensor.wait_ge(k.small.taps, 16)
     k.nc.tensor.wait_ge(k.act, n.act)
+    k.nc.tensor.wait_ge(k.dve, n.dve)
     return consts.turn(k, n, k.a.vr2, 88, 7, k.a.vc2[:, 0:88])
 def columns(k, n):
     k.nc.tensor.wait_ge(k.small.citri, 112)
--- a/src/schedule.py
+++ b/src/schedule.py
@@ -77,7 +77,7 @@
         load3.latent(k)
         n = vectors.pad(k, n, k.a.wgate)
         n = cache.keys(k, n, 4)
-        n = cache.latents(k, n, 3, ((6, 7, 0), (5, 4, 0), (6, 7, 1)))
+        n = cache.latents(k, n, 3, ((6, 7, 0), (5, 4, 0), (6, 7, 2)))
         before = n.act
         n = up.run(k, n, False, free, down.rows(k, n, before))
         n = n._replace(pe=n.pe + 1)
~~~

The bank 7 conflict in first() should disappear, and the bank 5 write in half() should come after the copy of bank 5 into latT4. The check likely passes; if it does not, a further unordered pair in a section that was not read in full is the likeliest failure.

~~~text
tile_stack_loftr_citri_dsdec.py: 49 modules, 1617 lines
Relative error of output 0 in the simulator: 2.717e-03
Relative error of output 1 in the simulator: 4.004e-03
Relative error of output 2 in the simulator: 4.575e-03
1 passed
~~~

The fix was run again with one part left out at a time (lines of the changed kernel):
- src/citri/load.py:13: needed; without it: E   concourse.bass_interp.WorkerRaceCondition: Worker process crashed during simulation: 1 (exit code 1), 2 (exit code 1), 3 (exit code 1), 4 (exit code 1), 5 (exit code 1), 6 (exit code 1), 7 (exit c
- src/schedule.py:80: needed; without it: E   concourse.bass_interp.WorkerRaceCondition: Worker process crashed during simulation: 5 (exit code 1)

## Why

The change put cache.latents directly before load2.taps in first() of src/schedule.py. The last vector copy there, bank 7 into latT1, counts on k.dve, while taps in src/citri/load.py made tensor wait for small.taps and k.act before transposing vr2 into bank 7. The first run named this pair in a PsumBankConflict. With a k.dve wait in taps and the last latents entry in half() raised from 1 to 2, the check passed; leaving out either part gave a WorkerRaceCondition. Those two outputs, as printed, name no pair, so the missing order between scalar's copy of bank 5 and the bank 5 write in down.rows remains an inference.

In this kernel, the k.act wait in taps held without the latents copies ahead of it, failed with them, and held again beside a k.dve wait.

Read before the verdict: src/schedule.py:1-80, src/common/arena.py:1-80, src/dsdec/cache.py:1-75, src/common/stream.py:1-40, src/common/consts.py:7-50, src/citri/load.py:1-22, src/common/transposes.py:1-20.
